# Will this change to a Trainium2 kernel pass its check?

The kernel runs 3 model parts in a row (tinystar, lstm, stablelm) on the 8 cores of one Trainium2 chip. It is written with Tile and Bass and kept as a source tree under src/, which a build step joins into one file. The check builds it, runs it in the instruction-level simulator with the race detector on, and compares the outputs with a reference. The source before the change passes.

## The change

~~~diff
--- a/src/duet.py
+++ b/src/duet.py
@@ -40,12 +40,12 @@
     def pieces(self):
         low, high = (0, 1), (2, 3)
         return (
-            (self.pump(2), self.second_drive, self.own_inputs(0), self.by_step(2), self.by_step(3), self.drive(1, low)),
-            (self.pump(2), self.own_inputs(1), self.drive(1, high), self.turn(3)),
+            (self.pump(2), self.second_drive, self.own_inputs(0), self.by_step(2), self.by_step(3), self.drive(1, low), self.turn(3)),
+            (self.pump(2), self.own_inputs(1), self.drive(1, high), self.turn(6)),
             (self.pump(2), self.project(0), self.first_rows, self.by_step(4), self.by_step(5), self.drive(2, low)),
-            (self.pump(2), self.own_inputs(2), self.drive(2, high), self.statistics, self.turn(3)),
+            (self.pump(2), self.own_inputs(2), self.drive(2, high), self.statistics, self.turn(5)),
             (self.pump(2), self.by_step(6), self.by_step(7), self.drive(3, low), self.turned),
-            (self.pump(2), self.own_inputs(3), self.drive(3, high), self.qkv(0)),
+            (self.pump(2), self.own_inputs(3), self.drive(3, high), self.qkv(0), self.turn(3)),
             (self.pump(2), self.project(1), self.qkv(1)),
             (self.pump(2), self.project(2), self.qkv(2), self.rotate),
         )
@@ -83,26 +83,18 @@
     def decode(self):
         with Section(self.lanes, "decode") as s:
             d = attend.Decode(s, self.arena, self.c, self.sl)
-            weights = lambda g: (d.rows(g), d.top(g), d.weigh(g))
             d.prepare()
-            d.scores(0)
-            d.scores(1)
-            weights(0)
-            self.keys.turn(s, 24 - self.keys.next)
-            weights(1)
-            d.spread(0)
-            d.scores(2)
-            self.keys.turn(s, 4)
-            d.spread(1)
-            weights(2)
-            self.keys.turn(s, 4)
-            d.scores(3)
-            d.mix(0)
-            weights(3)
-            d.spread(2)
-            d.mix(1)
+            for g in range(4):
+                d.scores(g)
+            for g in range(4):
+                d.rows(g)
+                d.top(g)
+                d.weigh(g)
+                if g:
+                    d.spread(g - 1)
             d.spread(3)
-            d.mix(2)
+            for g in range(3):
+                d.mix(g)
             d.new_weights(0)
             d.new_weights(1)
             d.take(0)
~~~

## Review

The change moves key turns from the decode section into the pieces of src/duet.py and reorders scores, rows, top, weigh, spread and mix. This call lists where the keys object, its turn method and its next counter occur in src.

~~~text
$ grep -rnE 'keys|def turn|\.turn\(|\.next\b' src
src/duet.py:7:    def __init__(self, lanes, arena, c, ls, sl, keys, stream, exchange):
src/duet.py:9:        self.keys = keys
src/duet.py:11:    def turn(self, n):
src/duet.py:12:        return lambda s: self.keys.turn(s, n)
src/duet.py:34:    def turned(self, s):
src/duet.py:44:            (self.pump(2), self.own_inputs(1), self.drive(1, high), self.turn(3)),
src/duet.py:46:            (self.pump(2), self.own_inputs(2), self.drive(2, high), self.statistics, self.turn(3)),
src/duet.py:65:            steps.run(lanes, arena, c, ls, n, self.exchange, self.turn(5), pieces, sends)
src/duet.py:91:            self.keys.turn(s, 24 - self.keys.next)
src/duet.py:95:            self.keys.turn(s, 4)
src/duet.py:98:            self.keys.turn(s, 4)
src/tinystar/layers.py:3:def run(lanes, arena, c, p, stream, exchange, ins, between, before_last, keys):
src/tinystar/layers.py:6:        project.run(lanes, arena, c, p, l, keys)
src/tinystar/layers.py:17:        ffn.run(lanes, arena, c, p, l, keys, stream, ((1, 8), (1, 12))[l])
src/tinystar/project.py:12:        n = norm.turn(s, c, 6 + h, ps, [p.xn[:, k::KT] for k in range(3 * h, 3 * h + 3)], ready)
src/tinystar/project.py:24:def keys_values(s, arena, p, l, tiles):
src/tinystar/project.py:57:            cached.turn(s, 3, (s.act,))
src/tinystar/project.py:60:        keys_values(s, arena, p, l, tiles)
src/tinystar/project.py:64:            cached.turn(s, 4)
src/tinystar/ffn.py:59:            cached.turn(s, 3, (s.act,))
src/tinystar/attend.py:13:    def keys(self):
src/tinystar/attend.py:36:        keys = p.kvall[self.l][:].rearrange("p r (j i) -> p j r i", i=16)
src/tinystar/attend.py:41:            nc.tensor.matmul(out[:, 0:tiles * P], lhsT=lhs, rhs=keys[:, b:b + tiles], start=True, stop=not last)
src/tinystar/attend.py:65:    def turn(self, g, j):
src/tinystar/attend.py:146:                a.keys()
src/tinystar/attend.py:150:                a.turn(g, j)
src/schedule.py:12:from src.stablelm.keys import Keys
src/schedule.py:20:    halves = stablelm_load.cache(sl.keys, ins["stablelm_k_past"], 2)
src/schedule.py:21:    keys = [halves[i:i + 2] for i in range(0, len(halves), 2)]
src/schedule.py:30:    return [*first, wkv, *keys[0], w_q1, w_o1, *keys[1], *second[3:9], w_back, w_in, *keys[2], *keys[3], *second[9:], *keys[4], *start,
src/schedule.py:31:            *(half for pair in keys[5:] for half in pair), *values, w_o]
src/schedule.py:40:    keys = Keys(lanes, arena, c, sl)
src/schedule.py:50:        tinystar.run(lanes, arena, c, ts, stream, exchange, ins, between, before_last, keys)
src/schedule.py:51:        Duet(lanes, arena, c, ls, sl, keys, stream, exchange).run(ts.x, outputs)
src/common/norm.py:19:def turn(s, c, bank, ps, tiles, ready):
src/common/arena.py:9:    "keys": (96 * KB + 47616, 64 * KB),
src/common/order.py:30:        self.lanes, self.name, self.keys, self.credits, self.arrivals = lanes, name, {}, {}, {}
src/common/order.py:38:        self.guard = self.lanes.tc.tile_critical(name=self.name, done=self.keys)
src/common/order.py:63:                self.keys.setdefault((lane.sem, min(n, lane.n)), []).extend(t[:] for t in tensors)
src/common/order.py:66:                    self.keys.setdefault((lane.sem, lane.n), []).extend(t[:] for t in self.ends.get(lane, {}).values())
(56 lines in all)
~~~

The grep shows src/schedule.py line 12 imports Keys from src/stablelm/keys.py, and lines 57, 59 and 64 of src/tinystar turn some keys earlier. The output was cut at 40 lines. This call reads src/stablelm/keys.py to see what turn writes, what it waits for and how next advances.

~~~text
$ cat -n src/stablelm/keys.py | sed -n '1,80p'
1	from src.common.types import P
2	from src.stablelm.config import CHUNK
3	BLOCK = 4
4	class Keys:
5	    def __init__(self, lanes, arena, c, p):
6	        self.nc, self.arena, self.c, self.p = lanes.nc, arena, c, p
7	        self.next, self.section, self.copied = 0, None, {}
8	    def turn(self, s, n, lanes=None):
9	        if self.section is not s:
10	            self.section, self.copied = s, {}
11	        nc, lanes = self.nc, lanes or (s.dve, s.act)
12	        for q in range(self.next, self.next + n):
13	            at, ps = q * BLOCK % CHUNK, self.arena.bank16(4 + q % 2)
14	            tensor = self.p.keys[q * BLOCK // CHUNK]
15	            block = tensor[:, at:at + BLOCK, :].rearrange("p b n -> p (b n)")
16	            lane = lanes[q % len(lanes)]
17	            s.arrived(s.pe, tensor)
18	            s.claim(s.pe, 4 + q % 2)
19	            if q - 2 in self.copied:
20	                s.pe.wait(*self.copied[q - 2])
21	            for i in range(8):
22	                last = nc.tensor.transpose(ps[:, i * P:(i + 1) * P], block[:, i * P:(i + 1) * P], self.c.ident[:])
23	            k = s.pe.mark(last)
24	            lane.wait(s.pe, k)
25	            self.copied[q] = (lane, lane.mark((nc.scalar.copy if lane is s.act else nc.vector.tensor_copy)(block, ps)))
26	            s.give(4 + q % 2, *self.copied[q])
27	            s.give(("turned", tensor.name), *self.copied[q])
28	            s.done(s.pe, tensor, self.c.ident, self.arena.pairs[2])
29	            s.done(lane, tensor, self.arena.pairs[2])
30	        self.next += n
~~~

The schedule orders the cache halves among the weight loads at lines 30 and 31 of src/schedule.py, which matters to when a pair has been sent. This call reads src/schedule.py whole: in which order are the key halves loaded?

~~~text
$ cat -n src/schedule.py | sed -n '1,60p'
1	from src.common.arena import Arena
2	from src.common.consts import Consts
3	from src.common.exchange import Exchange
4	from src.common.order import Lanes, Section
5	from src.common.stream import Stream
6	from src.duet import Duet
7	from src.outputs import Outputs
8	from src.lstm import load as lstm_load
9	from src.lstm.config import STEPS
10	from src.lstm.plan import Plan as LstmPlan
11	from src.stablelm import load as stablelm_load
12	from src.stablelm.keys import Keys
13	from src.stablelm.plan import Plan as StablelmPlan
14	from src.tinystar import layers as tinystar
15	from src.tinystar import load as tinystar_load
16	from src.tinystar.plan import Plan as TinystarPlan
17	SENDS = 2 + STEPS + STEPS + 1 + 1 + STEPS // 2 + 2 + 1
18	def all_loads(ins, c, ts, ls, sl):
19	    first, second = tinystar_load.loads(ins, ts, 0), tinystar_load.loads(ins, ts, 1)
20	    halves = stablelm_load.cache(sl.keys, ins["stablelm_k_past"], 2)
21	    keys = [halves[i:i + 2] for i in range(0, len(halves), 2)]
22	    values = stablelm_load.cache(sl.values, ins["stablelm_v_past"], 2)
23	    w_q, w_k, w_v, w_o = stablelm_load.weights(ins, sl)
24	    slots = ts.slots.tensors
25	    for load in values[12:14]:
26	        load.over(sl.w[2])
27	    w_back, w_in, h0a, h0b, c0, *rest = lstm_load.loads(ins, c, ls)
28	    start = [c0.over(slots[6]), *rest, w_v.over(slots[6]), h0a.over(slots[0]), w_q.over(slots[0]), h0b.over(slots[1]), w_k.over(slots[1])]
29	    wkv, w_q1, w_o1 = second[:3]
30	    return [*first, wkv, *keys[0], w_q1, w_o1, *keys[1], *second[3:9], w_back, w_in, *keys[2], *keys[3], *second[9:], *keys[4], *start,
31	            *(half for pair in keys[5:] for half in pair), *values, w_o]
32	def run(tc, ins, outs):
33	    nc = tc.nc
34	    arena, lanes = Arena(nc), Lanes(tc)
35	    ts, ls, sl = TinystarPlan(arena), LstmPlan(arena), StablelmPlan(arena)
36	    outputs = Outputs(nc, outs)
37	    c = Consts(lanes, arena)
38	    stream = Stream(lanes)
39	    stream.add(all_loads(ins, c, ts, ls, sl))
40	    keys = Keys(lanes, arena, c, sl)
41	    buffers = [*(t[:] for t in (*ts.kvall, *ls.xt, *ls.state, sl.x, *sl.mixall, sl.y2all)), *outputs.buffers()]
42	    vectors = lanes.dma("sl_vectors")
43	    with Exchange(tc, SENDS, buffers) as exchange:
44	        def between():
45	            with Section(lanes, "sl_small") as s:
46	                stablelm_load.small(s, ins, sl, vectors)
47	        def before_last():
48	            with Section(lanes, "sl_columns") as s:
49	                stablelm_load.columns(s, arena, c, sl, 4)
50	        tinystar.run(lanes, arena, c, ts, stream, exchange, ins, between, before_last, keys)
51	        Duet(lanes, arena, c, ls, sl, keys, stream, exchange).run(ts.x, outputs)
52	    nc.sync.dma_start(out=outs[2][:, :], in_=sl.y2all[:].rearrange("b r n -> b (r n)"))
~~~

The loads take the keys pair by pair. The lines show that src/duet.py passes self.turn(5) to steps.run at line 65 as well as the turns inside the pieces. This call reads src/lstm/steps.py: how often is the turn(5) callback run?

~~~text
$ cat -n src/lstm/steps.py | sed -n '1,70p'
1	from src.common.order import Section
2	from src.lstm import cell
3	def run(lanes, arena, c, p, n, exchange, wait, pieces, after):
4	    i, t = divmod(n, 2)
5	    with Section(lanes, f"step{n}") as s:
6	        if n == 0:
7	            state = p.h0t
8	            first, ready = cell.back(s, arena, p, 0, 0, state)
9	            wait(s)
10	            ready, _ = (cell.by_step(s, s.dve, p, 0, k) for k in range(2))
11	            s.pe.wait(s.dve, ready)
12	            cell.drive(s, arena, c, p, 0, range(4), (0,))
13	            first = ready = s.pe.n
14	            s.done(s.pe, state)
15	        else:
16	            state = p.state[(n - 1) // 2]
17	            first, ready = cell.back(s, arena, p, i, t, state[:, (n - 1) % 2])
18	            s.hand(s.pe, state)
19	        cell.advance(s, arena, p, i, t, ready)
20	        s.sp.wait(s.pe, first)
21	        for piece in pieces:
22	            piece(s)
23	    exchange.gather(p.state[i][:, t], p.send[t][:])
24	    for piece in after:
25	        piece()
~~~

Loads are queued in the order of src/schedule.py lines 30 and 31. Pump and s.arrived decide whether a key chunk is present when it is turned. This call reads src/common/stream.py: what does pump send, and what does a load wait for before its bytes are overwritten?

~~~text
$ cat -n src/common/stream.py | sed -n '1,80p'
1	RING = 10
2	class Load:
3	    def __init__(self, tensor, *copies, run=None):
4	        self.tensor, self.copies, self.names, self.run = tensor, copies, [tensor.name], run
5	    def over(self, *tensors):
6	        self.names += [t.name for t in tensors]
7	        return self
8	class Slots:
9	    def __init__(self, tensors):
10	        self.tensors, self.put, self.got = tensors, 0, 0
11	    def free(self, s, *tensors):
12	        s.hand(s.pe, *tensors)
13	        for t in tensors:
14	            s.give(t.name, s.pe)
15	    def load(self, view):
16	        self.put += 1
17	        t = self.tensors[(self.put - 1) % len(self.tensors)]
18	        return Load(t, (t[:], view), run=1536)
19	    def halves(self, low, high):
20	        load = self.load(low)
21	        half = load.tensor.shape[0] // 2
22	        return Load(load.tensor, (load.tensor[0:half], low), (load.tensor[half:], high), run=1536)
23	    def take(self):
24	        self.got += 1
25	        return self.tensors[(self.got - 1) % len(self.tensors)]
26	class Stream:
27	    def __init__(self, lanes):
28	        self.lanes = lanes
29	        self.rings = [lanes.dma(f"ring{i}") for i in range(RING)]
30	        self.loads, self.sent = [], 0
31	    def add(self, loads):
32	        self.loads += loads
33	    def pump(self, s, n=1):
34	        for load in self.loads[self.sent:self.sent + n]:
35	            lane = self.rings[self.sent % RING]
36	            s.sp.wait(lane, lane.n)
37	            s.claim(s.sp, *load.names)
38	            for out, in_ in load.copies:
39	                s.load(lane, out, in_, run=load.run)
40	            s.hand(lane, load.tensor)
41	            s.arrivals.setdefault(load.tensor.name, []).append((lane, lane.n))
42	            self.sent += 1
~~~

Decode now holds no turns, so its four scores together need all 32 blocks (24 plus 8, lines 91, 95 and 98 of src/duet.py before the change) turned beforehand. The key tensors' chunk size and the number of load halves decide which load a block needs. This call lists CHUNK, PER, GROUPS and the like, the cache loader and the key tiles in src/stablelm: how many tensors, blocks and halves are there?

~~~text
$ grep -rnE 'CHUNK|PER\b|GROUPS|def cache|values|keys\b' src/stablelm
src/stablelm/config.py:6:GROUPS, PER = 4, 32
src/stablelm/config.py:7:CHUNK = 16
src/stablelm/plan.py:2:from src.stablelm.config import BATCH, CHUNK, GROUPS, HALF, HEADS, KT, OWN, PER, ROT, RUN
src/stablelm/plan.py:14:        self.place = const.take("sl_place", [P, PER], F32)
src/stablelm/plan.py:15:        self.quarter = const.take("sl_quarter", [P, GROUPS], F32)
src/stablelm/plan.py:18:        keys = arena.region("keys")
src/stablelm/plan.py:19:        self.keys = [keys.take(f"sl_k{i}", [P, CHUNK, RUN], BF16) for i in range(BATCH // CHUNK)]
src/stablelm/plan.py:20:        self.values = [arena.region(name, skip=skip).take(f"sl_v{i}", [P, CHUNK, RUN], BF16) for i, (name, skip) in enumerate(VALUES)]
src/stablelm/plan.py:27:        self.stat = early.take("sl_stat", [P, 8, GROUPS], F32)
src/stablelm/plan.py:35:        self.quarters = late.take("sl_quarters", [P, GROUPS, P], F32)
src/stablelm/plan.py:36:        self.turned = late.take("sl_turned", [P, GROUPS, P], F32)
src/stablelm/plan.py:37:        self.back = late.take("sl_back", [P, GROUPS, P], BF16)
src/stablelm/plan.py:38:        self.weights = late.take("sl_weights", [P, GROUPS, P], BF16)
src/stablelm/plan.py:39:        self.px = [late.take(f"sl_px{g}", [P, 2, 8, PER], BF16) for g in range(GROUPS)]
src/stablelm/attend.py:2:from src.stablelm.config import CHUNK, E, GROUPS, HEADS, OWN, PER, SCALE
src/stablelm/attend.py:16:        for keys in p.keys[2 * g:2 * g + 2]:
src/stablelm/attend.py:17:            s.claim(s.pe, ("turned", keys.name))
src/stablelm/attend.py:18:        for b in range(g * PER, (g + 1) * PER):
src/stablelm/attend.py:19:            keys = p.keys[b // CHUNK]
src/stablelm/attend.py:21:                at = (2 * (b % PER) + pair) * 8
src/stablelm/attend.py:22:                last = nc.tensor.matmul(ps[:, at:at + 8], lhsT=keys[:, b % CHUNK, pair * P:(pair + 1) * P], rhs=p.qx[:, :, b],
src/stablelm/attend.py:25:        s.done(s.pe, p.qx, self.arena.pairs[g // 2], *p.keys[2 * g:2 * g + 2])
src/stablelm/attend.py:31:            rows = slice(h * PER, (h + 1) * PER)
src/stablelm/attend.py:68:            rows = slice(h * PER, (h + 1) * PER)
src/stablelm/attend.py:80:        ps = self.arena.bank(4 + g)[:, 0:8 * PER]
src/stablelm/attend.py:81:        for b in range(g * PER, (g + 1) * PER):
src/stablelm/attend.py:82:            values, at = p.values[b // CHUNK], b % PER * 8
src/stablelm/attend.py:83:            s.arrived(s.pe, values)
src/stablelm/attend.py:85:                last = nc.tensor.matmul(ps[:, at:at + 8], lhsT=values[:, b % CHUNK, pair * P:(pair + 1) * P], rhs=p.px[g][:, pair, :, b % PER],
src/stablelm/attend.py:86:                                        start=at == 0 and pair == 0, stop=b % PER == PER - 1 and pair == 1, skip_group_check=True)
src/stablelm/attend.py:88:        s.done(s.pe, p.px[g], self.arena.pairs[2 + g // 2], *p.values[2 * g:2 * g + 2])
src/stablelm/attend.py:91:        src = self.arena.bank(4 + g)[:, 0:8 * PER].rearrange("p (b h s) -> p s h b", h=HEADS, s=2)
src/stablelm/attend.py:96:            counts.append((lane, lane.mark(do(p.m1[rows, :, g * PER:(g + 1) * PER], src[rows, t]))))
src/stablelm/load.py:4:from src.stablelm.config import BATCH, CHUNK, E, GROUPS, KT, OWN, PER
src/stablelm/load.py:24:    for g in range(GROUPS):
src/stablelm/load.py:25:        rows = slice(g * PER, (g + 1) * PER)
src/stablelm/load.py:32:def cache(tensors, src, parts=1):
src/stablelm/load.py:33:    n = CHUNK // parts
src/stablelm/load.py:35:    return [Load(t, (t[:, k * n:(k + 1) * n, :], view(CHUNK * i + k * n)), run=512) for i, t in enumerate(tensors) for k in range(parts)]
src/stablelm/heads.py:3:from src.stablelm.config import BATCH, E, EPS, GROUPS, HALF, HEADS, KT, OWN, PER, ROT
(51 lines in all)
~~~

Grep: GROUPS is 4, PER 32, CHUNK 16, so with BLOCK 4 each key tile has 4 blocks, and each half (8 of 16 entries, src/stablelm/load.py line 33) has 2. This call reads src/tinystar/layers.py: how many loads does it pass to attend and ffn to pump before the Duet begins?

~~~text
$ cat -n src/tinystar/layers.py | sed -n '1,40p'
1	from src.tinystar import attend, ffn, project, start
2	from src.tinystar.config import E, LAYERS
3	def run(lanes, arena, c, p, stream, exchange, ins, between, before_last, keys):
4	    gap, vectors = start.run(lanes, arena, c, p, stream, ins)
5	    for l in range(LAYERS):
6	        project.run(lanes, arena, c, p, l, keys)
7	        exchange.gather(p.kvall[l][:], p.kv[:])
8	        if l == 0:
9	            start.later(lanes, arena, c, p, ins, gap, vectors)
10	        attend.run(lanes, arena, c, p, l, stream, (7, 12)[l])
11	        if l == 0:
12	            start.second_vectors(lanes, arena, c, p)
13	            lanes.nc.gpsimd.memset(p.qt[E:E + 1, :, :], 0.0)
14	            between()
15	        else:
16	            before_last()
17	        ffn.run(lanes, arena, c, p, l, keys, stream, ((1, 8), (1, 12))[l])
~~~

The lists first and second in src/schedule.py come from tinystar_load.loads, whose length is not yet known. This call reads src/tinystar/load.py: how many Load entries does each layer have?

~~~text
$ cat -n src/tinystar/load.py | sed -n '1,60p'
1	import concourse.bass as bass
2	from src.common.stream import Load
3	from src.common.types import P, Alu
4	from src.tinystar.config import B_A, B_KV, B_M, B_Q, B_UP, D, E, G_A, G_M, HEADS, KT, SCALE
5	def first(s, ins, c, p, lane):
6	    view = ins["tinystar_x"].rearrange("(i c) d -> i c d", c=8)[:, bass.ds(c.pid, 1), :]
7	    return s.load(lane, p.xn[:], view.rearrange("i c d -> i (c d)"), p.xn)
8	def key_value_weights(ins, p, l):
9	    view = lambda name: ins[name][l, :, :].rearrange("(p k) n -> p k n", k=KT)
10	    return Load(p.wkv[l], (p.wkv[l][:, :, 0:E], view("tinystar_w_k")), (p.wkv[l][:, :, E:P], view("tinystar_w_v")))
11	def vectors(s, ins, p, l, lane):
12	    load = lambda out, in_: s.load(lane, out, in_, engine=None if l else s.lanes.nc.scalar)
13	    for at, name in ((G_A, "g_a"), (B_A, "b_a"), (G_M, "g_m"), (B_M, "b_m")):
14	        load(p.vec16[l][:, at:at + KT], ins["tinystar_" + name][l, :].rearrange("(p k) -> p k", k=KT))
15	    load(p.vec16[l][:, B_UP:B_Q].rearrange("p (b k) -> p b k", k=KT), ins["tinystar_b_up"][l, :].rearrange("(b p k) -> p b k", p=P, k=KT))
16	    heads = ins["tinystar_b_q"][l, :].rearrange("(h e) -> h e", e=E)
17	    for h, name in enumerate(("b_k", "b_v")):
18	        cols = slice(h * E, (h + 1) * E)
19	        load(p.vrows[l][0:HEADS, cols], heads)
20	        load(p.vrows[l][HEADS:HEADS + 1, cols], ins["tinystar_" + name][l:l + 1, :])
21	    for h, name in enumerate(("b_o", "b_down")):
22	        load(p.rows[l][0:1, h * D:(h + 1) * D], ins["tinystar_" + name][l:l + 1, :])
23	    s.done(lane, p.vrows[l], p.rows[l], p.vec16[l])
24	def vector_columns(s, arena, c, p, l, bank, lane):
25	    nc = s.lanes.nc
26	    n = HEADS + 1
27	    ps = arena.bank16(bank)[:, 0:n]
28	    s.pe.wait(lane, lane.n)
29	    k = s.pe.mark(nc.tensor.transpose(ps, p.vrows[l][:], c.ident[0:n, 0:n]))
30	    s.done(s.pe, p.vrows[l])
31	    s.dve.wait(lane, lane.n)
32	    s.dve.mark(nc.vector.tensor_copy(p.vec[l][:, 0:B_Q], p.vec16[l][:]))
33	    s.dve.wait(s.pe, k)
34	    s.dve.mark(nc.vector.tensor_scalar(p.vec[l][:, B_Q:B_KV], ps[:, 0:HEADS], SCALE, None, Alu.mult))
35	    s.dve.mark(nc.vector.tensor_copy(p.vec[l][:, B_KV:B_KV + 1], ps[:, HEADS:n]))
36	    s.done(s.dve, p.vec[l], p.vec16[l])
37	def blocks(ins, p, l):
38	    view = lambda name: ins[name][l, :, :].rearrange("(p k) n -> p k n", k=KT)
39	    up = view("tinystar_w_up")
40	    down = ins["tinystar_w_down"][l, :, :].rearrange("(b p k) n -> b p k n", p=P, k=KT)
41	    w_o = ins["tinystar_w_o"][l, :, :].rearrange("(u k e) n -> u e k n", u=2, e=E)
42	    loads = [p.slots.load(view("tinystar_w_q")), p.slots.halves(w_o[0], w_o[1])]
43	    return loads + [p.slots.load(up[:, :, b * D:(b + 1) * D]) for b in range(4)] + [p.slots.load(down[b]) for b in range(4)]
44	def loads(ins, p, l):
45	    return [key_value_weights(ins, p, l), *blocks(ins, p, l)]
~~~

The loads w_back, w_in, h0a, h0b, c0 and rest come from lstm_load.loads, whose length counts in full ahead of the key pairs from the sixth (keys[5]) onward. This call reads src/lstm/load.py: how many entries does rest hold?

~~~text
$ cat -n src/lstm/load.py | sed -n '1,50p'
1	import concourse.bass as bass
2	from src.common.stream import Load
3	from src.common.types import P
4	from src.lstm.config import GATES, HID
5	def gate_columns(pid, w, src):
6	    view = src.rearrange("(k p) (g c u) -> p g c k u", p=P, g=4, c=8)
7	    return Load(w, *((w[:, :, q * P:(q + 1) * P], view[:, g, bass.ds(pid, 1), :, :].rearrange("p c k u -> p (c k) u")) for q, g in enumerate(GATES)))
8	def own(pid, view):
9	    return view[:, bass.ds(pid, 1)]
10	def loads(ins, c, p):
11	    bias = ins["lstm_b_in"].rearrange("(o g c u) -> o g c u", o=1, g=4, c=8)
12	    b_in = Load(p.b_in, *((p.b_in[:, q * P:(q + 1) * P], bias[:, g, bass.ds(c.pid, 1), :].rearrange("o c u -> o (c u)")) for q, g in enumerate(GATES)))
13	    c0 = own(c.pid, ins["lstm_c0"].rearrange("b (c u) -> b c u", c=8)).rearrange("b c u -> b (c u)")
14	    b_row = own(c.pid, ins["lstm_b_o"].rearrange("(o c n) -> o c n", o=1, c=8)).rearrange("o c n -> o (c n)")
15	    w_own = own(c.pid, ins["lstm_w_o"].rearrange("(k p) (c u) -> p c k u", p=P, c=8)).rearrange("p c k u -> p (c k) u")
16	    h0 = [Load(t, (t[:], ins["lstm_h0"][:, i * HID // 2:(i + 1) * HID // 2])) for i, t in enumerate(p.h0)]
17	    return [gate_columns(c.pid, p.w_back, ins["lstm_w_back"]), gate_columns(c.pid, p.w_in, ins["lstm_w_in"]), *h0, Load(p.c0, (p.c0[:], c0)),
18	            Load(p.b_row, (p.b_row[:], b_row)), b_in, Load(p.w_own, (p.w_own[:], w_own))]
~~~

The number of blocks turned before Duet decides whether 32 are reached. Grep showed cached.turn at lines 57 and 64 of src/tinystar/project.py and line 59 of src/tinystar/ffn.py. This call reads the end of src/tinystar/project.py: for which layers do the turns of 3 and 4 run?

~~~text
$ cat -n src/tinystar/project.py | sed -n '50,70p'
50	    s.done(s.pe, p.ht, *arena.pairs[1:])
51	    s.done(s.dve, p.qt, p.vec[l])
52	    s.done(s.act, p.qt, p.vec[l])
53	def run(lanes, arena, c, p, l, cached):
54	    norm.power(lanes, c, p)
55	    with Section(lanes, f"project{l}") as s:
56	        if l:
57	            cached.turn(s, 3, (s.act,))
58	        tiles = normed(s, arena, c, p, l, G_A, B_A)
59	        s.done(s.dve, p.mv, p.xn, *p.x)
60	        keys_values(s, arena, p, l, tiles)
61	        s.done(s.pe, p.xn, c.ident)
62	        queries(s, arena, p, l, p.slots.take(), tiles)
63	        if l:
64	            cached.turn(s, 4)
65	        s.done(s.dve, p.ht, p.rstd)
66	        s.done(s.act, p.ht)
~~~

The turn of 3 in src/tinystar/ffn.py and its two pumps need their layer condition. This call reads lines 43 to 75 of src/tinystar/ffn.py: for which layers does that turn run, and how many loads does each layer pump?

~~~text
$ cat -n src/tinystar/ffn.py | sed -n '43,75p'
43	        groups.append(n)
44	    return groups
45	def run(lanes, arena, c, p, l, cached, stream, loads):
46	    pairs = arena.pairs
47	    with Section(lanes, f"out{l}") as s:
48	        w_o = p.slots.take()
49	        residual(s, arena, c, p, l, p.mix, [w_o], 0, lambda k: None)
50	        warm(s, arena, 0, c.ident[:], w_o[:, 0, 0:512], 0 if l else 7)
51	        p.slots.free(s, w_o)
52	        stream.pump(s, loads[0])
53	        norm.finish_stats(s, p, EPS)
54	        s.done(s.pe, p.mix, p.rows[l], c.ones, pairs[1], *(() if l else (c.ident,)))
55	        s.done(s.dve, pairs[1], *p.x)
56	    norm.power(lanes, c, p)
57	    with Section(lanes, f"ffn{l}") as s:
58	        if l:
59	            cached.turn(s, 3, (s.act,))
60	        tiles = normed(s, arena, c, p, l, G_M, B_M)
61	        s.done(s.dve, p.mv, p.xn)
62	        ups = [p.slots.take() for _ in range(4)]
63	        groups = up(s, arena, p, l, ups, tiles)
64	        s.done(s.pe, p.ht, p.xn, pairs[0], pairs[2], pairs[3])
65	        s.done(s.act, p.ht, p.hid, p.vec[l], pairs[0], pairs[2], pairs[3])
66	        stream.pump(s, loads[1])
67	        downs = [p.slots.take() for _ in range(4)]
68	        residual(s, arena, c, p, l, p.hid, downs, D, lambda k: s.pe.wait(s.act, groups[k // 4]))
69	        p.slots.free(s, *downs)
70	        s.done(s.pe, p.hid, p.rows[l], pairs[1], c.ident, c.ones)
71	        norm.finish_stats(s, p, EPS)
72	        s.done(s.dve, p.ht, p.vec[l], pairs[1], pairs[3], *p.x)
~~~

src/schedule.py line 30 counts 11, 1, 2, 2, 2, 6, 2, 4, 2, 2, 9 entries, so 43 before keys[5]; the pumps read so far are 1, 8, 1, 12, plus 7 and 12 passed to attend. This call lists each pump in src: does any other pump shift that count?

~~~text
$ grep -rnE 'pump\(|LAYERS =|BATCH =|BATCH,|stream\.sent|\.sent\b' src
src/duet.py:13:    def pump(self, n):
src/duet.py:14:        return lambda s: self.stream.pump(s, n)
src/duet.py:43:            (self.pump(2), self.second_drive, self.own_inputs(0), self.by_step(2), self.by_step(3), self.drive(1, low)),
src/duet.py:44:            (self.pump(2), self.own_inputs(1), self.drive(1, high), self.turn(3)),
src/duet.py:45:            (self.pump(2), self.project(0), self.first_rows, self.by_step(4), self.by_step(5), self.drive(2, low)),
src/duet.py:46:            (self.pump(2), self.own_inputs(2), self.drive(2, high), self.statistics, self.turn(3)),
src/duet.py:47:            (self.pump(2), self.by_step(6), self.by_step(7), self.drive(3, low), self.turned),
src/duet.py:48:            (self.pump(2), self.own_inputs(3), self.drive(3, high), self.qkv(0)),
src/duet.py:49:            (self.pump(2), self.project(1), self.qkv(1)),
src/duet.py:50:            (self.pump(2), self.project(2), self.qkv(2), self.rotate),
src/duet.py:72:            self.stream.pump(s, len(self.stream.loads) - self.stream.sent)
src/tinystar/config.py:1:LAYERS = 2
src/tinystar/start.py:38:        stream.pump(s, 2)
src/tinystar/ffn.py:52:        stream.pump(s, loads[0])
src/tinystar/ffn.py:66:        stream.pump(s, loads[1])
src/tinystar/attend.py:140:        stream.pump(s, loads)
src/common/stream.py:30:        self.loads, self.sent = [], 0
src/common/stream.py:33:    def pump(self, s, n=1):
src/common/stream.py:34:        for load in self.loads[self.sent:self.sent + n]:
src/common/stream.py:35:            lane = self.rings[self.sent % RING]
src/common/stream.py:42:            self.sent += 1
src/stablelm/config.py:1:BATCH, D, HEADS, E, PAST = 128, 2048, 4, 64, 128
src/stablelm/plan.py:2:from src.stablelm.config import BATCH, CHUNK, GROUPS, HALF, HEADS, KT, OWN, PER, ROT, RUN
src/stablelm/load.py:4:from src.stablelm.config import BATCH, CHUNK, E, GROUPS, KT, OWN, PER
src/stablelm/heads.py:3:from src.stablelm.config import BATCH, E, EPS, GROUPS, HALF, HEADS, KT, OWN, PER, ROT
~~~

The grep over src answers the pumps: with the 2 at line 38 of src/tinystar/start.py, 43 loads are sent before step 0, and no other pump shifts the count; step 0 then sends both halves of keys[5]. The exchange and src/outputs.py were not opened. Does the changed kernel pass?

## Verdict

1. The change turns 3, 6, 5, 3 key blocks in steps 0, 1, 3, 5 and none in decode, where scores now run first.
2. Block count: tinystar turns 3+4+3=10, step 0's wait 5, pieces 3+6+5+3=17; total 32, which scores needs.
3. Unloaded keys weigh most. Pumps 2+7+1+8+12+1+12=43 equal the 11+1+2+2+2+6+2+4+2+2+9 loads before keys[5]. Steps 0, 1, 2 send halves 10-11, 12-13, 14-15. Blocks 15-17 need halves 7-8, 18-23 need 9-11, 24-28 need 12-14, 29-31 need 14-15: each was sent in an earlier section. This is closed through the ring hand (src/common/stream.py line 40).
4. The exchange was not opened; a deadlock there stays open but is unlikely.

Forecast: passes.

## The check

~~~text
tile_stack_tinystar_lstm_stablelm.py: 34 modules, 1545 lines
Relative error of output 0 in the simulator: 4.693e-03
Relative error of output 1 in the simulator: 4.977e-03
Relative error of output 2 in the simulator: 6.113e-03
1 passed
~~~

## What the pass rests on

The verdict's answer was right: the changed kernel passed. The choice on which it rests is likely the pumps of steps 1 and 2, which send halves 12 to 15 before step 3 turns blocks 24 to 28. This call asks: does any tile of another tensor lie in the key region, so that unloaded bytes have an older writer?

~~~text
$ grep -rnE 'region\(' src
src/tinystar/start.py:32:    gap = arena.region("act", skip=36 * 1024).take("gap", [P, 2 * P], F32)
src/tinystar/plan.py:6:        act = arena.region("act")
src/tinystar/plan.py:10:        act = arena.region("act", skip=12 * 1024)
src/tinystar/plan.py:31:        const = arena.region("const", skip=2048)
src/tinystar/plan.py:33:        late = arena.region("act", skip=43904)
src/tinystar/plan.py:40:        ring = arena.region("ring")
src/common/arena.py:31:    def region(self, name, skip=0):
src/common/consts.py:7:        region = arena.region("const")
src/common/consts.py:12:        scratch = arena.region("ring")
src/lstm/plan.py:5:        early = arena.region("act", skip=3072)
src/lstm/plan.py:7:        act = arena.region("act", skip=12 * 1024)
src/lstm/plan.py:19:        self.y0 = arena.region("act", skip=46080).take("y0", [P, FT * P], BF16)
src/lstm/plan.py:20:        const = arena.region("const", skip=11 * 1024)
src/lstm/plan.py:24:        raw = arena.region("raw")
src/lstm/plan.py:27:        self.h0 = [arena.region("ring", skip=(8 + 9 * i) * 1024).take(f"ls_h0{i}", [SEQS, HID // 2], BF16) for i in range(2)]
src/lstm/plan.py:28:        late = arena.region("ring", skip=62 * 1024)
src/stablelm/plan.py:7:        const = arena.region("const", skip=14 * KB + 512)
src/stablelm/plan.py:16:        self.w = [arena.region("ring", skip=skip * KB).take(f"sl_w{n}", [P, KT, OWN], BF16) for n, skip in (("q", 0), ("k", 9), ("v", 54))]
src/stablelm/plan.py:17:        self.w_o = arena.region("ring", skip=9 * KB).take("sl_w_o", [P, KT, OWN], BF16)
src/stablelm/plan.py:18:        keys = arena.region("keys")
src/stablelm/plan.py:20:        self.values = [arena.region(name, skip=skip).take(f"sl_v{i}", [P, CHUNK, RUN], BF16) for i, (name, skip) in enumerate(VALUES)]
src/stablelm/plan.py:21:        early = arena.region("act")
src/stablelm/plan.py:28:        early = arena.region("act", skip=3 * KB)
src/stablelm/plan.py:33:        self.xn = arena.region("act", skip=43904).take("sl_xn", [P, HALF], BF16)
src/stablelm/plan.py:34:        late = arena.region("act", skip=12 * KB)
src/stablelm/plan.py:41:        self.ht = arena.region("act", skip=26112).take("sl_ht", [P, KT, P], BF16)
src/stablelm/plan.py:42:        late = arena.region("act", skip=26112)
~~~

The edited pieces are known only from the diff. This call reads the pieces in src/duet.py: what do the lines of steps 1, 2 and 3 say?

~~~text
$ cat -n src/duet.py | sed -n '40,52p'
40	    def pieces(self):
41	        low, high = (0, 1), (2, 3)
42	        return (
43	            (self.pump(2), self.second_drive, self.own_inputs(0), self.by_step(2), self.by_step(3), self.drive(1, low), self.turn(3)),
44	            (self.pump(2), self.own_inputs(1), self.drive(1, high), self.turn(6)),
45	            (self.pump(2), self.project(0), self.first_rows, self.by_step(4), self.by_step(5), self.drive(2, low)),
46	            (self.pump(2), self.own_inputs(2), self.drive(2, high), self.statistics, self.turn(5)),
47	            (self.pump(2), self.by_step(6), self.by_step(7), self.drive(3, low), self.turned),
48	            (self.pump(2), self.own_inputs(3), self.drive(3, high), self.qkv(0), self.turn(3)),
49	            (self.pump(2), self.project(1), self.qkv(1)),
50	            (self.pump(2), self.project(2), self.qkv(2), self.rotate),
51	        )
52	    def sends(self):
~~~

The grep answers the question: line 18 of src/stablelm/plan.py is the one place in src where a region named keys is taken, so unloaded halves likely have no older writer. Does taking two loads out of each of steps 1 and 2, with the last pump still sending the remainder, leave step 3's turns too early?

Steps 1 and 2 each send two loads, halves 12 to 15, before step 3 turns blocks 24 to 28. Without these pumps step 3 itself sends halves 12 and 13, which s.arrived awaits, so blocks 24 to 27 of the seventh key tile are correct. Block 28 is in half 14 of the eighth tile, whose load is not sent until step 4. Its transposes on s.pe read bytes that no load has written, so the kernel should stop at line 22 of src/stablelm/keys.py on an uninitialized read.

~~~diff
--- a/src/duet.py
+++ b/src/duet.py
@@ -41,8 +41,8 @@
         low, high = (0, 1), (2, 3)
         return (
             (self.pump(2), self.second_drive, self.own_inputs(0), self.by_step(2), self.by_step(3), self.drive(1, low), self.turn(3)),
-            (self.pump(2), self.own_inputs(1), self.drive(1, high), self.turn(6)),
-            (self.pump(2), self.project(0), self.first_rows, self.by_step(4), self.by_step(5), self.drive(2, low)),
+            (self.own_inputs(1), self.drive(1, high), self.turn(6)),
+            (self.project(0), self.first_rows, self.by_step(4), self.by_step(5), self.drive(2, low)),
             (self.pump(2), self.own_inputs(2), self.drive(2, high), self.statistics, self.turn(5)),
             (self.pump(2), self.by_step(6), self.by_step(7), self.drive(3, low), self.turned),
             (self.pump(2), self.own_inputs(3), self.drive(3, high), self.qkv(0), self.turn(3)),
~~~

The build should succeed and the run should stop with a bad read: the transposes of block 28 in step 3, at line 22 of src/stablelm/keys.py, likely read uninitialized bytes of the eighth key tile sl_k7.

~~~text
tile_stack_tinystar_lstm_stablelm.py: 34 modules, 1545 lines
E   concourse.bass_interp.WorkerFailure: Worker process crashed during simulation: 1 (exit code 1), 2 (exit code 1), 3 (exit code 1)
E   Worker 1 raised bass_rust.NonfiniteError: banks45 has 131072 nan elements, 100%
E   caused by RuntimeError: in instruction I-2819: OpDebugInfo(OpDebugInfoData { op_name: None, tensorizer_id: None, filename: Some("tile_stack_tinystar_lstm_stablelm.py"), lineno: Some(931), bass_funcname: Some("stablelm_keys__Keys.turn"), kernel_name: Some("test_tile_stack_tinystar_lstm_stablelm:timed_kernel"), 
E   (The other workers' errors are in this exception's `raised`, and on stderr.)
1 failed
~~~

## Why

The change passes with each key half sent before Keys.turn (src/stablelm/keys.py) transposes its blocks. After 43 loads, the pumps of steps 0, 1 and 2 in src/duet.py send halves 10 to 15; step 3 turns blocks 24 to 28, which need halves 12 to 14. With the pumps of steps 1 and 2 removed, half 14 is sent only in step 4, and the run failed in Keys.turn. The printed message names neither block nor step, and no run isolates the reordered decode.

The try slipped on the form of the failure: it forecast an uninitialized read of sl_k7, but the check raised NonfiniteError, with banks45 100% nan.

In these runs, turns held where the halves they need had been sent in earlier sections, and the version whose step 3 turns came before the send of half 14 failed.

Read before the verdict: src/stablelm/keys.py:1-80, src/schedule.py:1-60, src/lstm/steps.py:1-70, src/common/stream.py:1-80, src/tinystar/layers.py:1-40, src/tinystar/load.py:1-60, src/lstm/load.py:1-50, src/tinystar/project.py:50-70, src/tinystar/ffn.py:43-75.
